# Will this change to a Trainium2 kernel pass its check?

The kernel runs 3 model parts in a row (gemma270, modernb, openelm) on the 8 cores of one Trainium2 chip. It is written with Tile and Bass and kept as a source tree under src/, which a build step joins into one file. The check builds it, runs it in the instruction-level simulator with the race detector on, and compares the outputs with a reference. The source before the change passes.

## The change

~~~diff
--- a/src/common/consts.py
+++ b/src/common/consts.py
@@ -53,7 +53,7 @@
     return pieces
 def gain_columns(core, rows, first, last):
     n = last - first
-    ps = core.arena.bank(7, [n], BF16)
+    ps = core.arena.bank(6, [n], BF16)
     core.nc.tensor.transpose(ps[:, 0:n], rows[0:n], core.tile("ident")[0:n, 0:n])
     core.nc.vector.tensor_copy(core.tile("gains")[:, first:last], ps[:, 0:n])
 def affine(core, out, src, scale, shift):
--- a/src/common/core.py
+++ b/src/common/core.py
@@ -1,4 +1,5 @@
 from src.common.acttable import ActTable
+from src.common.warm import Warm
 class Core:
     def __init__(self, tc, ins, outs, arena, scratch):
         self.tc, self.nc, self.ins, self.outs, self.arena, self.scratch = tc, tc.nc, ins, outs, arena, scratch
@@ -7,6 +8,7 @@
         self.gathered = {}
         self.columns = {}
         self.act = ActTable(self)
+        self.warm = Warm(self)
     def tile(self, name):
         return self.arena.tile(name)
     def tmp(self, tag, shape, dtype, bufs=2):
--- a/src/common/norms.py
+++ b/src/common/norms.py
@@ -20,13 +20,14 @@
     sq = core.tmp(tag, [P, *shape], BF16)
     core.nc.scalar.activation(sq[:], src, ACT.Square)
     return sq
-def rms(core, sums, x, shape, n, eps):
-    column_sums(core, sums, squares(core, x, shape), shape[0])
+def rms(core, sums, x, shape, n, eps, gap=0):
+    last = column_sums(core, sums, squares(core, x, shape), shape[0])
+    core.warm.fill(last, gap)
     return rstd(core, sums, n, eps)
 def rms_scale(core, out, x, gains, sums, n, eps):
     shape = x.shape[1:]
     z = core.tmp("work_a", [P, *shape], F32)
     core.nc.vector.tensor_tensor(z[:], x[:], gains, ALU.mult)
-    r = rms(core, sums, x[:], shape, n, eps)
+    r = rms(core, sums, x[:], shape, n, eps, 800)
     core.nc.vector.tensor_tensor(out[:], z[:], r[:].unsqueeze(1).to_broadcast([P, *shape]), ALU.mult)
 
--- /dev/null
+++ b/src/common/warm.py
@@ -0,0 +1,18 @@
+from src.common.hw import BANK_F32
+from src.common.order import after
+BANK = 7
+COLUMN_NS = 0.5
+class Warm:
+    def __init__(self, core):
+        self.core = core
+        self.out = None
+    def fill(self, last, ns):
+        core = self.core
+        zeros = core.tile("zeros")
+        if self.out is None:
+            self.out = core.arena.bank(BANK, [BANK_F32])
+            core.nc.vector.memset(zeros[:], 0.0)
+        for _ in range(round(ns / COLUMN_NS / BANK_F32)):
+            mm = core.nc.tensor.matmul(self.out[:, 0:BANK_F32], core.tile("ident")[:], zeros[:], start=True, stop=True)
+            after(core, mm, last)
+
--- a/src/gemma270/config.py
+++ b/src/gemma270/config.py
@@ -15,12 +15,12 @@
         self.key_tiles = size // 16
         self.hidden_step = hidden_step
         self.score_banks, self.turn_banks, self.mix_bank = banks["scores"], banks["turn"], banks["mix"]
-        self.out_bank, self.sum_bank = banks["out"], banks["sums"]
-A = Group("A", 0, 64, 4, scores=(4, 5), turn=(0, 7), mix=6, out=3, sums=3)
-B = Group("B", 64, 96, 2, scores=(4, 5, 6, 7), turn=(0, 1), mix=2, out=2, sums=1)
+        self.out_bank, self.sum_bank, self.query_banks = banks["out"], banks["sums"], banks["queries"]
+A = Group("A", 0, 64, 4, scores=(4, 5), turn=(0, 1), mix=6, out=3, sums=3, queries=(6,))
+B = Group("B", 64, 96, 2, scores=(4, 5, 6), turn=(0, 1), mix=2, out=2, sums=1, queries=(6, 2))
 GROUPS = (A, B)
 HIDDEN_BANKS = (0, 1)
-KEY_BANK, VALUE_BANK, QUERY_BANKS = 4, 5, (6, 7)
+KEY_BANK, VALUE_BANK = 4, 5
 G_A, G_QN, G_KN, G_A2, G_M, G_M2 = 0, 10, 14, 18, 28, 38
 def gain_row(ins, name, first, count):
     return ins[f"gemma270_{name}"].rearrange("l (k p) -> (l k) p", p=128), first, count, 1
--- a/src/gemma270/ffn.py
+++ b/src/gemma270/ffn.py
@@ -8,7 +8,7 @@
         self.acc, self.sums = output_bank(core, g)
         self.last = self.product = None
     def add(self):
-        add_normed(self.core, self.g, self.acc, self.sums, G_M2 + 5 * self.i, self.core.tile(f"g{self.i}.eps2{self.g.tag}"))
+        add_normed(self.core, self.g, self.acc, self.sums, self.last, G_M2 + 5 * self.i, self.core.tile(f"g{self.i}.eps2{self.g.tag}"))
     def down(self, f):
         core, s, n = self.core, f"g{self.i}.", self.g.size
         hid, w = core.tile(s + "hid" + self.g.tag), core.stream[f"{s}w_down{f // 4}"]
--- a/src/gemma270/plan.py
+++ b/src/gemma270/plan.py
@@ -2,7 +2,7 @@
 from src.common.hw import BF16, F32, I32
 from src.common.stream import rows_of
 from src.gemma270.config import A, DIM_TILES, GROUPS, HIDDEN_TILES, LAYERS, TOKENS
-STAGES = ["g0.preA", "g0.preB", "g0.attA", "g0.attB", "g0.outA", "g0.outB", "g0.ffnA", "g0.postA", "g1.preA", "g0.ffnB"]
+STAGES = ["g0.preA", "g0.preB", "g0.attA", "g0.outA", "g0.attB", "g0.ffnA", "g0.outB", "g0.postA", "g1.preA", "g0.ffnB"]
 STAGES += ["g1.attA", "g1.preB", "g1.outA", "g1.ffnA", "g1.attB", "g1.postA", "g1.outB", "g1.ffnB", "g1.postB"]
 def buffers():
     n = TOKENS
--- a/src/gemma270/project.py
+++ b/src/gemma270/project.py
@@ -8,11 +8,13 @@
     bank = core.arena.bank(g.out_bank, [DIM_TILES * n])
     own = g.sum_bank == g.out_bank
     return view(bank, DIM_TILES, n), bank[:, DIM_TILES * n : (DIM_TILES + 1) * n] if own else None
-def add_normed(core, g, ps, sums, first_gain, plus=None):
+def add_normed(core, g, ps, sums, last, first_gain, plus=None):
     n, x, v = g.size, core.tile("g.x" + g.tag), core.nc.vector
     shape = [P, DIM_TILES, n]
     sums = core.arena.bank(g.sum_bank, [n])[:, 0:n] if sums is None else sums
-    norms.column_sums(core, sums, norms.squares(core, ps, [DIM_TILES, n]), DIM_TILES)
+    core.warm.fill(last, 500)
+    done = norms.column_sums(core, sums, norms.squares(core, ps, [DIM_TILES, n]), DIM_TILES)
+    core.warm.fill(done, 1500)
     z = core.tmp("work_a", shape, F32)
     v.tensor_tensor(z[:], ps, core.gain_block(first_gain, DIM_TILES, n), ALU.mult)
     r = norms.rstd(core, sums, DIM, EPS, plus=plus)
@@ -23,8 +25,8 @@
     m, w = core.tile(s + "mix" + g.tag), core.stream[s + "w_o"]
     ps, sums = output_bank(core, g)
     for o in range(DIM_TILES):
-        chain(core, ps[:, o, :], [(w[:, 2 * a + e, cols(o)], m[:, e, a, :]) for a in range(4) for e in range(2)])
-    add_normed(core, g, ps, sums, G_A2 + 5 * i)
+        last = chain(core, ps[:, o, :], [(w[:, 2 * a + e, cols(o)], m[:, e, a, :]) for a in range(4) for e in range(2)])
+    add_normed(core, g, ps, sums, last, G_A2 + 5 * i)
     x, h, r, plus = (core.tile(t + g.tag) for t in ("g.x", s + "h2", s + "r2", s + "eps2"))
     core.nc.vector.tensor_tensor(h[:], x[:], core.gain_block(G_M + 5 * i, DIM_TILES, n), ALU.mult)
     sums = core.arena.bank(g.sum_bank, [n])[:, 0:n]
--- a/src/gemma270/qkv.py
+++ b/src/gemma270/qkv.py
@@ -4,7 +4,7 @@
 from src.common.hw import ACT
 from src.common.matmul import chain, cols, project
 from src.common.order import as_written
-from src.gemma270.config import DIM, DIM_TILES, EPS, G_A, G_KN, G_QN, GROUPS, HEAD, KEY_BANK, QUERY_BANKS, VALUE_BANK
+from src.gemma270.config import DIM, DIM_TILES, EPS, G_A, G_KN, G_QN, GROUPS, HEAD, KEY_BANK, VALUE_BANK
 def tables(core, i, kinds="kq"):
     s = f"g{i}."
     cos, sin = core.tile("g.cos"), core.tile("g.sin")
@@ -39,7 +39,7 @@
     heads = 512 // (2 * n)
     c, sn = (core.tile(f"{s}q{x}")[:, :, g.cols] for x in "cs")
     for j, first in enumerate(range(0, 4, heads)):
-        ps = core.arena.bank(QUERY_BANKS[j], [heads * 2 * n])[:, 0 : heads * 2 * n].rearrange("p (h e n) -> p h e n", h=heads, e=2)
+        ps = core.arena.bank(g.query_banks[j], [heads * 2 * n])[:, 0 : heads * 2 * n].rearrange("p (h e n) -> p h e n", h=heads, e=2)
         for a in range(heads):
             for e in range(2):
                 done = project(core, ps[:, a, e, :], core.stream[s + "w_q"], cols(2 * (first + a) + e), h, DIM_TILES)
--- a/src/modernb/attend.py
+++ b/src/modernb/attend.py
@@ -5,20 +5,20 @@
 from src.modernb.config import KEY_TILES, PAIRS
 def scores(core, a):
     q, keys = core.tile("m.q"), core.tile("m.keys")
-    ps = core.arena.bank(a % 4, [512])
+    ps = core.arena.bank(a % 3, [512])
     pick = keys[:, :, a, :].rearrange("p r (j i) -> p j r i", i=16)
     core.nc.tensor.matmul(ps[:, 0:512], q[:, a].rearrange("p s n -> p (s n)"), pick, start=True, stop=False)
     core.nc.tensor.matmul(ps[:, 0:512], core.tile("ident")[:], core.tile("m.mask")[:], start=False, stop=True)
     return ps[:, 0:512]
 def mix(core, a, p):
     nc, vals, out = core.nc, core.tile("m.vals"), core.tile("m.mix")
-    ps = view(core.arena.bank(4 + a % 2, [512], BF16), KEY_TILES, P)
+    ps = view(core.arena.bank(3 + a % 2, [512], BF16), KEY_TILES, P)
     for j in range(KEY_TILES):
         nc.tensor.transpose(ps[:, j, :], p[:, cols(j)], core.tile("ident")[:])
     pt = core.tmp("turned", [P, KEY_TILES, P], BF16)
     copy = nc.vector.tensor_copy if a % 2 else nc.scalar.copy
     copy(pt[:], ps)
-    ps = core.arena.bank(6 + a % 2, [P])
+    ps = core.arena.bank(5 + a % 2, [P])
     chain(core, ps[:, 0:P], [(vals[:, j, cols(a)], pt[:, j, :]) for j in range(KEY_TILES)])
     for half, copy in enumerate((nc.vector.tensor_copy, nc.scalar.copy)):
         rows = slice(64 * half, 64 * half + 64)
--- a/src/modernb/output.py
+++ b/src/modernb/output.py
@@ -4,7 +4,7 @@
 from src.modernb.config import DIM_TILES, TOKENS
 def send(core):
     nc, y, rows = core.nc, core.tile("m.y"), core.tile("m.y_rows")
-    ps = view(core.arena.bank(7, [768], BF16), DIM_TILES, 128)
+    ps = view(core.arena.bank(6, [768], BF16), DIM_TILES, 128)
     for k in range(DIM_TILES):
         nc.tensor.transpose(ps[0:TOKENS, k, :], y[:, k, :], core.tile("ident")[:])
     nc.vector.tensor_copy(rows[:], ps[0:TOKENS].rearrange("p k f -> p (k f)"))
--- a/src/modernb/qkv.py
+++ b/src/modernb/qkv.py
@@ -33,7 +33,7 @@
     nc.gpsimd.memset(q[:], 0.0)
     with as_written(core, "PE"):
         take(core)
-        layer_norm(core, h, core.tile("m.x"), core.tile("m.x"), G_A, (6, 7))
+        layer_norm(core, h, core.tile("m.x"), core.tile("m.x"), G_A, (6, 5))
         a, b, _ = turned(core, 0, w["m.w_k"], h, 1.0)
         nc.vector.tensor_tensor(k[:], a[:], b[:], ALU.add)
         flat = lambda t: t.rearrange("p r k n -> p r (k n)")
--- a/src/openelm/attend.py
+++ b/src/openelm/attend.py
@@ -22,7 +22,7 @@
     pt, pt_new = core.tile("o.pt"), core.tile("o.pt_new")
     own = core.tmp("o_own", [P, SEQS], BF16)
     nc.vector.tensor_scalar(own[0:ROWS], core.tile("owner")[0:ROWS, 0:SEQS], p[:, PAST : PAST + 1], None, ALU.mult)
-    ts = view(core.arena.bank(7, [SLOTS * ROWS]), SLOTS, ROWS)
+    ts = view(core.arena.bank(0, [SLOTS * ROWS]), SLOTS, ROWS)
     for j in range(SLOTS):
         nc.tensor.matmul(ts[0:KEY_PARTS, j, :], p[:, j * KEY_PARTS : (j + 1) * KEY_PARTS], ident, start=True, stop=True)
     nc.vector.tensor_copy(pt[:], ts[0:KEY_PARTS])
--- a/src/openelm/cache.py
+++ b/src/openelm/cache.py
@@ -6,7 +6,7 @@
     return 64 * len(PAIRS[n])
 def key_columns(core, n):
     nc, past, keys = core.nc, core.stream["o.k_past"], core.tile("o.keys")
-    ps = view(core.arena.bank(4 + n % 4, [1024], BF16), SLOTS, KEY_PARTS)
+    ps = view(core.arena.bank(4 + n % 3, [1024], BF16), SLOTS, KEY_PARTS)
     for half, (c, k) in enumerate(PAIRS[n]):
         for j in range(SLOTS):
             out = ps[64 * half : 64 * half + 64, j, :]
--- a/src/openelm/ffn.py
+++ b/src/openelm/ffn.py
@@ -10,7 +10,7 @@
     ex = Exchange(core, [parts], 1)
     first = 0
     for f, m in enumerate(HIDDEN):
-        ps = view(core.arena.bank(4 + f, [2 * ALL_SEQS]), 2, ALL_SEQS)
+        ps = view(core.arena.bank((4, 5, 6, 0)[f], [2 * ALL_SEQS]), 2, ALL_SEQS)
         for j, name in enumerate(("o.w_gate", "o.w_up")):
             chain(core, ps[0:m, j, :], [(w[name][:, k, first : first + m], h[:, k]) for k in range(DIM_TILES)])
         g = core.tmp("act", [P, ALL_SEQS], BF16)
--- a/src/schedule.py
+++ b/src/schedule.py
@@ -18,6 +18,7 @@
         Buf("gains", [88], F32, "load", "end"),
         Buf("ident", [128], BF16, "load", "end"),
         Buf("ones", [128], BF16, "load", "end"),
+        Buf("zeros", [512], BF16, "load", "end"),
         Buf("head_ones", [128], BF16, "load", "end"),
         Buf("turn", [128], BF16, "late", "end"),
         Buf("owner", [4], BF16, "late", "end"),
@@ -80,10 +81,13 @@
     second_layer(core, first)
 def first_layer(core):
     g_attend.attend(core, 0, A)
-    g_attend.attend(core, 0, B)
     g_project.project_out(core, 0, A)
+    ffn = Ffn(core, 0, A).run(0, 8)
+    with behind(core, ffn.last):
+        g_attend.attend(core, 0, B)
+    ffn.run(8, 16)
     g_project.project_out(core, 0, B)
-    Ffn(core, 0, A).run(0, 16).add()
+    ffn.add()
     core.ex = g_qkv.exchange(core, 1)
     g_qkv.tables(core, 1)
     g_qkv.keys_values(core, 1, A, core.ex)
~~~

## Review

The diff reserves PSUM bank 7 for Warm and moves other tiles off it, and it adds a Buf named zeros and reorders STAGES in src/gemma270/plan.py. Which lines of src/ still ask for a bank, and where are STAGES, HIDDEN_BANKS and the Buf stages consumed?

~~~text
$ grep -rnE '\.bank\(|def bank|_banks|_BANKS?\b|STAGES|class Buf|class Arena|layer_norm\(|\.rms\(|rms_scale\(' src
src/modernb/norm.py:4:def layer_norm(core, out, x, xb, first_gain, banks):
src/modernb/norm.py:8:    sums = core.arena.bank(banks[0], [TOKENS])[:, 0:TOKENS]
src/modernb/norm.py:12:    sums = core.arena.bank(banks[1], [TOKENS])[:, 0:TOKENS]
src/modernb/norm.py:13:    norms.rms_scale(core, out, c, core.gain_block(first_gain, DIM_TILES, TOKENS), sums, DIM, EPS)
src/modernb/output.py:7:    ps = view(core.arena.bank(7, [768], BF16), DIM_TILES, 128)
src/modernb/project.py:8:    ps = view(core.arena.bank(0, [384]), DIM_TILES, TOKENS)
src/modernb/project.py:13:    layer_norm(core, core.tile("m.h2"), x1, xb, G_M, (1, 2))
src/modernb/ffn.py:9:        ps = view(core.arena.bank(3 + f % 4, [2 * TOKENS]), 2, TOKENS)
src/modernb/ffn.py:15:    ps = view(core.arena.bank(0, [384]), DIM_TILES, TOKENS)
src/modernb/attend.py:8:    ps = core.arena.bank(a % 4, [512])
src/modernb/attend.py:15:    ps = view(core.arena.bank(4 + a % 2, [512], BF16), KEY_TILES, P)
src/modernb/attend.py:21:    ps = core.arena.bank(6 + a % 2, [P])
src/modernb/load.py:11:    ps = view(core.arena.bank(3, [2 * TOKENS], BF16), 2, TOKENS)
src/modernb/qkv.py:16:    ps = view(core.arena.bank(bank, [384]), DIM_TILES, TOKENS)
src/modernb/qkv.py:24:    ps2 = view(core.arena.bank(bank + 1, [384]), DIM_TILES, TOKENS)
src/modernb/qkv.py:36:        layer_norm(core, h, core.tile("m.x"), core.tile("m.x"), G_A, (6, 7))
src/modernb/qkv.py:41:        ps = core.arena.bank(2, [1024])
src/schedule.py:11:STAGES = ["load"] + g_plan.STAGES[:10] + ["late"] + g_plan.STAGES[10:]
src/schedule.py:12:STAGES += ["o.cache", "m.qkv", "m.att", "m.out", "m.ffn", "o.qkv", "o.att", "o.out", "o.ffn", "end"]
src/schedule.py:113:    arena = Arena(tc, stack, buffers(), STAGES)
src/common/arena.py:4:class Buf:
src/common/arena.py:28:class Arena:
src/common/arena.py:55:    def bank(self, first, shape, dtype=F32, parts=P):
src/common/consts.py:56:    ps = core.arena.bank(7, [n], BF16)
src/common/norms.py:26:def rms_scale(core, out, x, gains, sums, n, eps):
src/gemma270/config.py:17:        self.score_banks, self.turn_banks, self.mix_bank = banks["scores"], banks["turn"], banks["mix"]
src/gemma270/config.py:22:HIDDEN_BANKS = (0, 1)
src/gemma270/config.py:23:KEY_BANK, VALUE_BANK, QUERY_BANKS = 4, 5, (6, 7)
src/gemma270/output.py:12:        ps = view(core.arena.bank(banks[s], [640], BF16), DIM_TILES, 128)
src/gemma270/project.py:8:    bank = core.arena.bank(g.out_bank, [DIM_TILES * n])
src/gemma270/project.py:14:    sums = core.arena.bank(g.sum_bank, [n])[:, 0:n] if sums is None else sums
src/gemma270/project.py:30:    sums = core.arena.bank(g.sum_bank, [n])[:, 0:n]
src/gemma270/plan.py:5:STAGES = ["g0.preA", "g0.preB", "g0.attA", "g0.attB", "g0.outA", "g0.outB", "g0.ffnA", "g0.postA", "g1.preA", "g0.ffnB"]
src/gemma270/plan.py:6:STAGES += ["g1.attA", "g1.preB", "g1.outA", "g1.ffnA", "g1.attB", "g1.postA", "g1.outB", "g1.ffnB", "g1.postB"]
src/gemma270/ffn.py:3:from src.gemma270.config import DIM_TILES, G_M2, HIDDEN_BANKS, HIDDEN_TILES
src/gemma270/ffn.py:22:            ps = core.arena.bank(HIDDEN_BANKS[t // step % 2], [step * 2 * n])[:, 0 : step * 2 * n].rearrange("p (f j n) -> p f j n", f=step, j=2)
src/gemma270/attend.py:21:        ps = core.arena.bank(g.score_banks[core.scores % len(g.score_banks)], [size])
src/gemma270/attend.py:35:        ps = view(core.arena.bank(g.turn_banks[core.turns % 2], [512], BF16), 4, P)
src/gemma270/attend.py:41:    ps = view(core.arena.bank(g.mix_bank, [256]), 2, P)
src/gemma270/load.py:14:        got = view(core.arena.bank(half, [480], BF16), 2 * len(tiles), 80)
(64 lines in all)
~~~

The grep stopped at 40 of 64 lines, so the list of banks is incomplete; it placed Arena and Buf in src/common/arena.py (lines 4, 28, 55), fed by STAGES at src/schedule.py:11 and 113. How does Arena turn a Buf's first and last stage into bytes, and what does bank() do when two tiles take one bank?

~~~text
$ cat -n src/common/arena.py | sed -n '1,75p'
1	from src.common.hw import BANK_BYTES, BANK_F32, BF16, F32, P, width
2	SBUF_BYTES = 207 * 1024
3	SCRATCH_BYTES = 29 * 1024
4	class Buf:
5	    def __init__(self, name, shape, dtype, first, last, parts=P):
6	        self.name, self.shape, self.dtype, self.first, self.last, self.parts = name, list(shape), dtype, first, last, parts
7	        size = width(dtype)
8	        for n in shape:
9	            size *= n
10	        self.bytes = -(-size // 32) * 32
11	        self.offset = None
12	def lay_out(bufs, stages):
13	    order = {s: i for i, s in enumerate(stages)}
14	    top, done = 0, []
15	    for b in sorted(bufs, key=lambda b: -b.bytes):
16	        lo, hi = order[b.first], order[b.last]
17	        assert lo <= hi, b.name
18	        near = sorted((d for d in done if order[d.first] <= hi and order[d.last] >= lo), key=lambda d: d.offset)
19	        at = 0
20	        for d in near:
21	            if at + b.bytes <= d.offset:
22	                break
23	            at = max(at, d.offset + d.bytes)
24	        b.offset = at
25	        done.append(b)
26	        top = max(top, at + b.bytes)
27	    return top
28	class Arena:
29	    def __init__(self, tc, stack, bufs, stages):
30	        self.bufs = {b.name: b for b in bufs}
31	        assert len(self.bufs) == len(bufs)
32	        self.fixed = lay_out(bufs, stages)
33	        self.ring_bytes = (SBUF_BYTES - SCRATCH_BYTES - self.fixed) // 64 * 64
34	        print("bytes: fixed", self.fixed, "ring", self.ring_bytes)
35	        assert self.ring_bytes > 0
36	        self.sbuf = stack.enter_context(tc.sbuf_pool(name="arena", bufs=1))
37	        self.psum = stack.enter_context(tc.psum_pool(name="banks", bufs=1))
38	        self.at = 0
39	        self.count = 0
40	        self.tiles = {}
41	    def tile(self, name):
42	        if name not in self.tiles:
43	            b = self.bufs[name]
44	            self.tiles[name] = self.sbuf.tile([b.parts, *b.shape], b.dtype, name=f"a_{b.name}", tag=f"a_{b.name}", offset=b.offset)
45	        return self.tiles[name]
46	    def chunk(self, name, shape, dtype=BF16, parts=P):
47	        size = width(dtype)
48	        for n in shape:
49	            size *= n
50	        size = -(-size // 64) * 64
51	        if self.at + size > self.ring_bytes:
52	            self.at = 0
53	        at, self.at = self.at, self.at + size
54	        return self.sbuf.tile([parts, *shape], dtype, name=f"w_{name}", tag=f"w_{name}", offset=self.fixed + at)
55	    def bank(self, first, shape, dtype=F32, parts=P):
56	        size = width(dtype)
57	        for n in shape:
58	            size *= n
59	        banks = -(-size // BANK_BYTES)
60	        assert first + banks <= 8
61	        self.count += 1
62	        whole = self.psum.tile([P, banks * BANK_F32 * 4 // width(dtype)], dtype, name=f"b{first}_{self.count}", tag=f"b{first}_{self.count}", offset=first * BANK_BYTES)
63	        return whole
64	def view(tile, *dims, parts=P, start=0):
65	    n = 1
66	    for d in dims:
67	        n *= d
68	    flat = tile[0:parts, start : start + n]
69	    if len(dims) == 1:
70	        return flat
71	    names = "abcd"[: len(dims)]
72	    return flat.rearrange(f"p ({' '.join(names)}) -> p {' '.join(names)}", **dict(zip(names, dims)))
~~~

lay_out in src/common/arena.py:15-24 keeps apart Bufs whose stage intervals overlap and may let others share bytes, and bank() at 55-63 makes a new PSUM tile at a fixed offset on each call. The diff places g0.attB before g0.ffnA, while first_layer now runs Ffn A hidden steps 0 to 8 before attend B. Which Bufs in the plan end or begin in those stages?

~~~text
$ cat -n src/gemma270/plan.py | sed -n '1,80p'
1	from src.common.arena import Buf
2	from src.common.hw import BF16, F32, I32
3	from src.common.stream import rows_of
4	from src.gemma270.config import A, DIM_TILES, GROUPS, HIDDEN_TILES, LAYERS, TOKENS
5	STAGES = ["g0.preA", "g0.preB", "g0.attA", "g0.attB", "g0.outA", "g0.outB", "g0.ffnA", "g0.postA", "g1.preA", "g0.ffnB"]
6	STAGES += ["g1.attA", "g1.preB", "g1.outA", "g1.ffnA", "g1.attB", "g1.postA", "g1.outB", "g1.ffnB", "g1.postB"]
7	def buffers():
8	    n = TOKENS
9	    b = [
10	        Buf("g.x_rows", [2, 640], BF16, "load", "load", parts=80),
11	        Buf("g.turn_rows", [2, 2, 128], BF16, "load", "load", parts=80),
12	        Buf("g.cos", [n], F32, "load", "g1.preA"),
13	        Buf("g.sin", [n], F32, "load", "g1.preA"),
14	        Buf("g.key_pos", [256], I32, "load", "g0.preB"),
15	        Buf("g.mask", [256], BF16, "g0.preB", "g1.attB"),
16	        Buf("g.y", [DIM_TILES, n], BF16, "g1.postA", "m.out"),
17	    ]
18	    for g in GROUPS:
19	        b.append(Buf("g.x" + g.tag, [DIM_TILES, g.size], F32, "load", "g1.post" + g.tag))
20	        b.append(Buf("g.y_rows" + g.tag, [2, 640], BF16, "g1.postA", "m.out", parts=g.size // 2))
21	    for i in range(LAYERS):
22	        for kind in ("qc", "qs", "kc", "ks"):
23	            b.append(Buf(f"g{i}.{kind}", [2, n], F32, f"g{i}.preA" if i == 0 else "g0.ffnA", f"g{i}.preB"))
24	        for g in GROUPS:
25	            s, t, m = f"g{i}.", g.tag, g.size
26	            early = "load" if i == 0 else "g0.ffnA"
27	            end = "ffn" + t
28	            b += [
29	                Buf(s + "h" + t, [DIM_TILES, m], BF16, s + "pre" + t, s + "pre" + ("B" if i == 0 else t)),
30	                Buf(s + "k" + t, [2, m], BF16, s + "pre" + t, s + "att" + t),
31	                Buf(s + "v" + t, [256], BF16, s + "pre" + t, s + "att" + t, parts=m),
32	                Buf(s + "q" + t, [2, g.blocks, 4, 32], BF16, s + "pre" + t, s + "att" + t),
33	                Buf(s + "qsq" + t, [2, g.blocks, 4, 32], BF16, s + "pre" + t, s + "att" + t),
34	                Buf(s + "rq" + t, [g.blocks], F32, s + "att" + t, s + "att" + t),
35	                Buf(s + "keys" + t, [8, 2, m], BF16, early, s + "attB"),
36	                Buf(s + "vals" + t, [g.key_tiles, 256], BF16, early, s + "attB"),
37	                Buf(s + "mix" + t, [2, 4, m], BF16, s + "att" + t, s + "out" + t),
38	                Buf(s + "h2" + t, [DIM_TILES, m], BF16, s + "out" + t, s + end),
39	                Buf(s + "r2" + t, [m], F32, s + "out" + t, s + end),
40	                Buf(s + "eps2" + t, [m], F32, s + "out" + t, f"g{i}.postA" if g is A else "g1.postB" if i else "g1.preB"),
41	                Buf(s + "hid" + t, [HIDDEN_TILES, m], BF16, s + "ffn" + t, s + end),
42	            ]
43	    return b
44	def weights(ins, i):
45	    w = lambda name: ins[f"gemma270_{name}"][i]
46	    s = f"g{i}."
47	    loads = [
48	        (s + "w_k", rows_of(w("w_k"), 5), [5, 256]),
49	        (s + "w_v", rows_of(w("w_v"), 5), [5, 256]),
50	        (s + "w_q", rows_of(w("w_q"), 5), [5, 1024]),
51	        (s + "w_o", rows_of(w("w_o"), 8), [8, 640]),
52	    ]
53	    for c in range(4):
54	        cols = slice(512 * c, 512 * c + 512)
55	        loads.append((f"{s}w_gate{c}", rows_of(w("w_gate")[:, cols], 5), [5, 512]))
56	        loads.append((f"{s}w_up{c}", rows_of(w("w_up")[:, cols], 5), [5, 512]))
57	        loads.append((f"{s}w_down{c}", rows_of(w("w_down")[cols, :], 4), [4, 640]))
58	    return loads
~~~

Plan lines 35-41 show g0.hidA beginning in g0.ffnA, like g1.keys and g1.qc (23, 26, 35), while g0.qB, g0.kB, g0.keysB and g0.valsB end in g0.attB (30-36); under the new STAGES these intervals are disjoint. The hazard is shared bytes while run(0, 8) precedes attend B. What other Bufs and stages does src/schedule.py define, and in which order does it call the gemma parts?

~~~text
$ cat -n src/schedule.py | sed -n '1,80p'
1	from src.common import consts, core as core_module
2	from src.common.arena import Arena, Buf
3	from src.common.hw import BF16, F32
4	from src.common.order import as_written, behind
5	from src.common.stream import Stream
6	from src.gemma270 import attend as g_attend, config as g_config, load as g_load, output as g_output, plan as g_plan, project as g_project, qkv as g_qkv
7	from src.gemma270.config import A, B
8	from src.gemma270.ffn import Ffn
9	from src.modernb import attend as m_attend, config as m_config, ffn as m_ffn, load as m_load, output as m_output, plan as m_plan, project as m_project, qkv as m_qkv
10	from src.openelm import attend as o_attend, cache as o_cache, config as o_config, ffn as o_ffn, output as o_output, plan as o_plan, project as o_project, qkv as o_qkv
11	STAGES = ["load"] + g_plan.STAGES[:10] + ["late"] + g_plan.STAGES[10:]
12	STAGES += ["o.cache", "m.qkv", "m.att", "m.out", "m.ffn", "o.qkv", "o.att", "o.out", "o.ffn", "end"]
13	def buffers():
14	    shared = [
15	        Buf("tables", [132], F32, "load", "late"),
16	        Buf("gain_rows", [128], BF16, "load", "load", parts=18),
17	        Buf("gain_rows2", [128], BF16, "load", "late", parts=70),
18	        Buf("gains", [88], F32, "load", "end"),
19	        Buf("ident", [128], BF16, "load", "end"),
20	        Buf("ones", [128], BF16, "load", "end"),
21	        Buf("head_ones", [128], BF16, "load", "end"),
22	        Buf("turn", [128], BF16, "late", "end"),
23	        Buf("owner", [4], BF16, "late", "end"),
24	        Buf("where", [2], F32, "load", "late"),
25	        Buf("eps", [8], F32, "load", "end"),
26	    ]
27	    return shared + g_plan.buffers() + m_plan.buffers() + o_plan.buffers()
28	def scale_gains(core, parts):
29	    g = core.tile("gains")
30	    for first, count, scale, shift in parts:
31	        consts.affine(core, g[:, first : first + count], g[:, first : first + count], scale, shift)
32	def begin(core):
33	    core.act.want("Exp")
34	    consts.make(core)
35	    g_load.key_positions(core)
36	    m_load.key_positions(core)
37	    x, turn = g_load.loads(core)
38	    gains = core.tile("gain_rows")
39	    for place, src in consts.gain_pieces(0, g_config.early_gains(core.ins)):
40	        core.nc.scalar.dma_start(out=gains[place], in_=src)
41	    consts.where(core)
42	    weights = g_plan.weights(core.ins, 0)
43	    core.stream.run([x, weights[0], turn, *weights[1:4], *late_loads(core)])
44	    g_load.x_to_columns(core)
45	    consts.gain_columns(core, gains, 0, 18)
46	    root = 640.0**0.5
47	    scale_gains(core, [(g_config.G_A, 10, root, root), (g_config.G_KN, 4, 16.0, 0.0)])
48	    g_load.turns_to_columns(core)
49	def late_loads(core):
50	    rows = g_config.late_gains(core.ins) + m_config.gain_rows(core.ins) + o_config.gain_rows(core.ins)
51	    return [(core.tile("gain_rows2"), consts.gain_pieces(18, rows)), m_load.loads(core), consts.table_load(core)]
52	def late_gains(core):
53	    consts.gain_columns(core, core.tile("gain_rows2"), 18, 88)
54	    root = 640.0**0.5
55	    scale_gains(core, [(g_config.G_A2, 30, root, root), (m_config.G_A, 24, 768.0**0.5, 0.0), (o_config.G_M, 12, 1536.0**0.5, 0.0), (o_config.G_KN, 1, 8.0, 0.0)])
56	def late_tables(core):
57	    consts.unpack_tables(core)
58	    m_load.to_columns(core)
59	    m_load.mask(core)
60	def gemma(core):
61	    keys, _ = o_plan.cache(core)
62	    ex = g_qkv.exchange(core, 0)
63	    g_qkv.tables(core, 0, "k")
64	    g_qkv.keys_values(core, 0, A, ex)
65	    sent, matmul = g_qkv.keys_values(core, 0, B, ex)
66	    ex.close()
67	    core.stream.hold(core.tile("g0.keysB"), core.tile("g0.valsB"))
68	    core.stream.run([*g_plan.weights(core.ins, 0)[4:], *g_plan.weights(core.ins, 1), keys, *m_plan.weights(core.ins)])
69	    g_qkv.tables(core, 0, "q")
70	    with behind(core, matmul), as_written(core, "PE"):
71	        _, turned = g_qkv.queries(core, 0, A)
72	        last = g_qkv.queries(core, 0, B)
73	    with behind(core, turned, sent):
74	        g_load.mask(core)
75	    with behind(core, *last, sent):
76	        late_gains(core)
77	    first = first_layer(core)
78	    with behind(core, first.last, first.product):
79	        late_tables(core)
80	    second_layer(core, first)
~~~

Plan lines 35-41 leave the order of execution open, which src/schedule.py decides; the diff's hunk changes first_layer and shows the call of second_layer. Which calls precede attend B?

~~~text
$ cat -n src/schedule.py | sed -n '80,150p'
80	    second_layer(core, first)
81	def first_layer(core):
82	    g_attend.attend(core, 0, A)
83	    g_attend.attend(core, 0, B)
84	    g_project.project_out(core, 0, A)
85	    g_project.project_out(core, 0, B)
86	    Ffn(core, 0, A).run(0, 16).add()
87	    core.ex = g_qkv.exchange(core, 1)
88	    g_qkv.tables(core, 1)
89	    g_qkv.keys_values(core, 1, A, core.ex)
90	    g_qkv.queries(core, 1, A)
91	    return Ffn(core, 0, B).run(0, 16)
92	def second_layer(core, before):
93	    before.add()
94	    with behind(core, before.last):
95	        g_attend.attend(core, 1, A)
96	    g_qkv.keys_values(core, 1, B, core.ex)
97	    core.ex.close()
98	    g_project.project_out(core, 1, A)
99	    g_qkv.queries(core, 1, B)
100	    ffn = Ffn(core, 1, A).run(0, 16)
101	    with behind(core, ffn.last):
102	        g_attend.attend(core, 1, B)
103	    ffn.add()
104	    g_output.finish(core, A)
105	    g_project.project_out(core, 1, B)
106	    ffn = Ffn(core, 1, B).run(0, 16)
107	    with behind(core, ffn.product):
108	        g_output.send(core, A, (4, 5))
109	    ffn.add()
110	    g_output.finish(core, B)
111	    g_output.store(core, A)
112	def run(tc, stack, ins, outs):
113	    arena = Arena(tc, stack, buffers(), STAGES)
114	    scratch = stack.enter_context(tc.sbuf_pool(name="scratch", bufs=2))
115	    core = core_module.Core(tc, ins, outs, arena, scratch)
116	    core.stream = Stream(core)
117	    begin(core)
118	    gemma(core)
119	    weights = o_plan.weights(core.ins)
120	    last = m_qkv.qkv(core)
121	    with behind(core, *last):
122	        for n in range(5):
123	            o_cache.key_columns(core, n)
124	    core.stream.hold(core.tile("m.keys"), core.tile("m.vals"))
125	    core.stream.run([*o_plan.cache(core)[1:], *weights])
126	    m_attend.attend(core)
127	    g_output.send(core, B, (0, 1))
128	    m_project.project_out(core)
129	    m_ffn.ffn(core)
130	    o_cache.value_rows(core)
131	    o_qkv.take(core)
132	    o_qkv.qkv(core)
133	    m_output.send(core)
134	    core.nc.gpsimd.memset(core.tile("o.q")[:], 0.0)
135	    o_qkv.place(core)
136	    o_attend.attend(core)
137	    o_project.project_out(core)
138	    g_output.store(core, B)
139	    m_output.store(core)
140	    o_ffn.ffn(core)
141	    o_output.finish(core)
~~~

Lines 81-91 show the old first_layer ending attend B before any Ffn A step, whereas the diff puts attend B between run(0, 8) and run(8, 16), so g0.hidA and g0.keysB live together. Which sizes and stages do the other Bufs have, and which constants set the shapes?

~~~text
$ grep -rnE 'Buf\(f?["'"'"'][^g]|Buf\([^"f]|blocks =|_TILES(, [A-Z_]+)* = |^(TOKENS|HEAD|DIM|LAYERS|SLOTS|ROWS|SEQS|ALL_SEQS|PAST|P|KEY_PARTS)\b.*=|Group\(|bufs\.|HIDDEN = |b \+=|\(Buf' src
src/modernb/config.py:1:TOKENS = 64
src/modernb/config.py:2:DIM = 768
src/modernb/config.py:3:DIM_TILES = 6
src/modernb/config.py:5:HIDDEN_TILES = 9
src/modernb/config.py:6:KEY_TILES = 4
src/modernb/plan.py:8:        Buf("m.turn_rows", [2, 4, 32], BF16, "late", "late", parts=n),
src/modernb/plan.py:9:        Buf("m.turn_raw", [2, 32], BF16, "load", "late", parts=n),
src/modernb/plan.py:10:        Buf("m.cos", [n], F32, "late", "m.qkv"),
src/modernb/plan.py:11:        Buf("m.sin", [n], F32, "late", "m.qkv"),
src/modernb/plan.py:12:        Buf("m.key_pos", [512], I32, "load", "late"),
src/modernb/plan.py:13:        Buf("m.gap", [512], F32, "late", "late"),
src/modernb/plan.py:14:        Buf("m.mask", [512], BF16, "late", "m.att"),
src/modernb/plan.py:15:        Buf("m.x", [DIM_TILES, n], BF16, "m.qkv", "m.out"),
src/modernb/plan.py:16:        Buf("m.x1", [DIM_TILES, n], F32, "m.out", "m.ffn"),
src/modernb/plan.py:17:        Buf("m.xb", [DIM_TILES, n], BF16, "m.out", "m.out"),
src/modernb/plan.py:18:        Buf("m.h", [DIM_TILES, n], BF16, "m.qkv", "m.qkv"),
src/modernb/plan.py:19:        Buf("m.k", [DIM_TILES, n], BF16, "m.qkv", "m.att"),
src/modernb/plan.py:20:        Buf("m.v", [768], BF16, "m.qkv", "m.att", parts=n),
src/modernb/plan.py:21:        Buf("m.q", [DIM_TILES, 2, n], BF16, "m.qkv", "m.att"),
src/modernb/plan.py:22:        Buf("m.keys", [8, DIM_TILES, n], BF16, "g1.ffnB", "m.att"),
src/modernb/plan.py:23:        Buf("m.vals", [4, 768], BF16, "g1.ffnB", "m.att"),
src/modernb/plan.py:24:        Buf("m.mix", [DIM_TILES, n], BF16, "m.att", "m.out"),
src/modernb/plan.py:25:        Buf("m.h2", [DIM_TILES, n], BF16, "m.out", "m.ffn"),
src/modernb/plan.py:26:        Buf("m.hid", [HIDDEN_TILES, n], BF16, "m.ffn", "m.ffn"),
src/modernb/plan.py:27:        Buf("m.y", [DIM_TILES, n], BF16, "m.ffn", "end"),
src/modernb/plan.py:28:        Buf("m.y_rows", [768], BF16, "m.ffn", "end", parts=n),
src/schedule.py:15:        Buf("tables", [132], F32, "load", "late"),
src/schedule.py:19:        Buf("ident", [128], BF16, "load", "end"),
src/schedule.py:20:        Buf("ones", [128], BF16, "load", "end"),
src/schedule.py:21:        Buf("head_ones", [128], BF16, "load", "end"),
src/schedule.py:22:        Buf("turn", [128], BF16, "late", "end"),
src/schedule.py:23:        Buf("owner", [4], BF16, "late", "end"),
src/schedule.py:24:        Buf("where", [2], F32, "load", "late"),
src/schedule.py:25:        Buf("eps", [8], F32, "load", "end"),
src/common/hw.py:4:P = 128
src/gemma270/config.py:1:LAYERS = 2
src/gemma270/config.py:2:DIM_TILES = 5
src/gemma270/config.py:3:DIM = 640
src/gemma270/config.py:5:HEAD = 256
src/gemma270/config.py:6:HIDDEN_TILES = 16
(93 lines in all)
~~~

The grep gave 40 of 93 lines: m.keys and m.vals begin in g1.ffnB, HIDDEN_TILES is 16 in src/gemma270/config.py, and no openelm line appeared. From plan lines 35 and 41, g0.keysB has 8*2*96*2 = 3072 bytes if B's size is 96, and g0.hidA 16*64*2 = 2048. Which openelm Bufs, named by schedule.py line 10, live through g0.attB and g0.ffnA and could shift them?

~~~text
$ cat -n src/openelm/plan.py | sed -n '1,60p'
1	from src.common import tokens
2	from src.common.arena import Buf
3	from src.common.hw import BF16, F32
4	from src.common.stream import rows_of
5	from src.openelm.config import ALL_SEQS, COUPLES, DIM_TILES, PAST, ROWS, SEQS
6	def buffers():
7	    return [
8	        Buf("o.keys", [COUPLES, PAST + 1], BF16, "o.cache", "o.att"),
9	        Buf("o.vals", [COUPLES, 8, 128], BF16, "m.ffn", "o.att", parts=120),
10	        Buf("o.x", [6, SEQS], F32, "o.qkv", "o.out"),
11	        Buf("o.h", [DIM_TILES, SEQS], BF16, "o.qkv", "o.qkv"),
12	        Buf("o.qk", [8, SEQS], BF16, "o.qkv", "o.att"),
13	        Buf("o.q", [COUPLES * ROWS], BF16, "o.qkv", "o.att"),
14	        Buf("o.v", [256], BF16, "o.qkv", "o.att", parts=SEQS),
15	        Buf("o.p", [PAST + 1], BF16, "o.att", "o.att", parts=ROWS),
16	        Buf("o.pt", [8, ROWS], BF16, "o.att", "o.att", parts=120),
17	        Buf("o.pt_new", [ROWS], BF16, "o.att", "o.att", parts=SEQS),
18	        Buf("o.mix_x", [4, SEQS], BF16, "o.att", "o.out"),
19	        Buf("o.mix_y", [4, SEQS], BF16, "o.att", "o.out", parts=64),
20	        Buf("o.x2", [DIM_TILES * SEQS], F32, "o.out", "o.ffn"),
21	        Buf("o.h2", [DIM_TILES * SEQS], BF16, "o.out", "o.ffn"),
22	        Buf("o.x2_all", [8, DIM_TILES * SEQS], F32, "o.out", "end"),
23	        Buf("o.h2_all", [8, DIM_TILES * SEQS], BF16, "o.out", "o.ffn"),
24	        Buf("o.hid", [4, ALL_SEQS], BF16, "o.ffn", "o.ffn"),
25	        Buf("o.part", [DIM_TILES * ALL_SEQS], BF16, "o.ffn", "end"),
26	        Buf("o.parts", [8, DIM_TILES * ALL_SEQS], BF16, "o.ffn", "end"),
27	        Buf("o.y", [DIM_TILES, ALL_SEQS], BF16, "end", "end"),
28	        Buf("o.y_rows", [1536], BF16, "end", "end", parts=ALL_SEQS),
29	    ]
30	def cache(core):
31	    own = lambda n: tokens.own(core, core.ins[f"openelm_{n}"].rearrange("(c r) k (p j) e -> r p c k (j e)", r=8, j=8))
32	    return [(f"o.{n}", [((slice(0, 120), c), own(n)[:, c]) for c in range(3)], [3, 3, 512], 120) for n in ("k_past", "v_past")]
33	def weights(ins):
34	    w = lambda name: ins[f"openelm_{name}"][:, :]
35	    heads = w("w_o").rearrange("(k g e) n -> k e g n", k=3, g=4)
36	    down = w("w_down")
37	    low, high = slice(0, 64), slice(64, 128)
38	    return [
39	        ("o.w_q", rows_of(w("w_q"), 12), [12, 768]),
40	        ("o.w_k", rows_of(w("w_k"), 12), [12, 192]),
41	        ("o.w_v", rows_of(w("w_v"), 12), [12, 192]),
42	        ("o.w_ox", [((low,), heads[0]), ((high,), heads[1])], [4, 1536]),
43	        ("o.w_oy", [((low,), heads[2])], [4, 1536]),
44	        ("o.w_gate", rows_of(w("w_gate"), 12), [12, 448]),
45	        ("o.w_up", rows_of(w("w_up"), 12), [12, 448]),
46	        ("o.w_down", [((slice(0, 128), slice(0, 3)), rows_of(down[0:384], 3)), ((low, 3), down[384:448])], [4, 1536]),
47	    ]
~~~

For the same hazard, src/common/arena.py lines 44 and 54 pass explicit offsets to pool.tile. Which files and lines of the Tile pages in docs/ say what happens when a new tile is placed on bytes of an older tile that still has later readers?

~~~text
$ grep -rnE 'overlap|offset=|released|[Dd]eadlock|stale' docs
(library or docs, not printed)
~~~

No openelm Buf starts before o.cache, so by arena.py 15-24 g0.keysB (load to attB) lands at 0, g0.valsB at 3072; g0.hidB (ffnB) at 0 pushes g1.keysB to 3072. Then g0.hidA (ffnA) fits at 0-2048, inside g0.keysB's 0-3072. Which instructions of the diff's run(0, 8) write g0.hidA, and what is ffn.last?

~~~text
$ cat -n src/gemma270/ffn.py | sed -n '1,50p'
1	from src.common.hw import ACT, ALU, BF16, F32, P
2	from src.common.matmul import cols, project
3	from src.gemma270.config import DIM_TILES, G_M2, HIDDEN_BANKS, HIDDEN_TILES
4	from src.gemma270.project import add_normed, output_bank
5	class Ffn:
6	    def __init__(self, core, i, g):
7	        self.core, self.i, self.g = core, i, g
8	        self.acc, self.sums = output_bank(core, g)
9	        self.last = self.product = None
10	    def add(self):
11	        add_normed(self.core, self.g, self.acc, self.sums, G_M2 + 5 * self.i, self.core.tile(f"g{self.i}.eps2{self.g.tag}"))
12	    def down(self, f):
13	        core, s, n = self.core, f"g{self.i}.", self.g.size
14	        hid, w = core.tile(s + "hid" + self.g.tag), core.stream[f"{s}w_down{f // 4}"]
15	        for o in range(DIM_TILES):
16	            start, stop = f == 0 and o == 0, f == HIDDEN_TILES - 1
17	            self.last = core.nc.tensor.matmul(self.acc[:, o, :], w[:, f % 4, cols(o)], hid[:, f, :], start=start, stop=stop, skip_group_check=True)
18	    def run(self, first, last):
19	        core, s, n, step = self.core, f"g{self.i}.", self.g.size, self.g.hidden_step
20	        h, hid, r = (core.tile(s + t + self.g.tag) for t in ("h2", "hid", "r2"))
21	        for t in range(first, last, step):
22	            ps = core.arena.bank(HIDDEN_BANKS[t // step % 2], [step * 2 * n])[:, 0 : step * 2 * n].rearrange("p (f j n) -> p f j n", f=step, j=2)
23	            for f in range(step):
24	                c, at = (t + f) // 4, cols((t + f) % 4)
25	                project(core, ps[:, f, 0, :], core.stream[f"{s}w_gate{c}"], at, h, DIM_TILES)
26	                project(core, ps[:, f, 1, :], core.stream[f"{s}w_up{c}"], at, h, DIM_TILES)
27	            a = core.tmp("act", [P, step, n], BF16)
28	            gate = core.tmp("gate", [P, step, n], F32)
29	            core.nc.vector.tensor_tensor(gate[:], ps[:, :, 0, :], r[:].unsqueeze(1).to_broadcast([P, step, n]), ALU.mult)
30	            core.act(a[:], gate[:], ACT.Gelu_apprx_tanh)
31	            self.product = core.nc.vector.tensor_tensor(hid[:, t : t + step, :], a[:], ps[:, :, 1, :], ALU.mult)
32	            for f in range(t - step, t):
33	                if f >= 0:
34	                    self.down(f)
35	        if last == HIDDEN_TILES:
36	            for f in range(HIDDEN_TILES - step, HIDDEN_TILES):
37	                self.down(f)
38	        return self
~~~

ffn.py:31 writes g0.hidA with nc.vector.tensor_tensor in steps of hidden_step; line 17 makes last a PE matmul reading g0.hidA, set within run(0, 8). The diff then puts attend B behind ffn.last. Does attend in src/gemma270/attend.py, named by the first grep, read g0.keysB, and through which tile access?

~~~text
$ cat -n src/gemma270/attend.py | sed -n '1,60p'
1	from src.common import softmax
2	from src.common.arena import view
3	from src.common.hw import BF16, P
4	from src.common.matmul import chain
5	from src.gemma270.config import A, B
6	from src.gemma270.qkv import row_scales
7	BANK_KEYS = 512
8	def key_tile(j):
9	    return (A, j) if j < A.key_tiles else (B, j - A.key_tiles)
10	def scores(core, i, g, b):
11	    s = f"g{i}."
12	    q = core.tile(s + "q" + g.tag)[:, :, b - g.first_block]
13	    n = 256 * (b + 1)
14	    out = []
15	    for first in range(0, n, BANK_KEYS):
16	        size = min(BANK_KEYS, n - first)
17	        masked = first + size == n
18	        owner, j = key_tile(first // P)
19	        keys = core.tile(s + "keys" + owner.tag)
20	        pick = lambda e: keys[:, :, e, 16 * j : 16 * j + size // 8].rearrange("p r (j i) -> p j r i", i=16)
21	        ps = core.arena.bank(g.score_banks[core.scores % len(g.score_banks)], [size])
22	        core.scores += 1
23	        for e in range(2):
24	            core.nc.tensor.matmul(ps[:, 0:size], q[:, e].rearrange("p h q -> p (h q)"), pick(e), start=e == 0, stop=e == 1 and not masked)
25	        if masked:
26	            core.nc.tensor.matmul(ps[:, size - 256 : size], core.tile("ident")[:], core.tile("g.mask")[:], start=False, stop=True)
27	        out.append(ps[:, 0:size])
28	    return out
29	def mix(core, i, g, b, p):
30	    nc, s = core.nc, f"g{i}."
31	    tiles = 2 * (b + 1)
32	    pt = core.tmp("turned", [P, 10, P], BF16)
33	    for first in range(0, tiles, 4):
34	        size = min(4, tiles - first)
35	        ps = view(core.arena.bank(g.turn_banks[core.turns % 2], [512], BF16), 4, P)
36	        for j in range(size):
37	            nc.tensor.transpose(ps[:, j, :], p[:, (first + j) * P : (first + j + 1) * P], core.tile("ident")[:])
38	        copy = nc.vector.tensor_copy if core.turns % 2 else nc.scalar.copy
39	        copy(pt[:, first : first + size, :], ps[:, 0:size, :])
40	        core.turns += 1
41	    ps = view(core.arena.bank(g.mix_bank, [256]), 2, P)
42	    for e in range(2):
43	        pairs = []
44	        for j in range(tiles):
45	            owner, t = key_tile(j)
46	            pairs.append((core.tile(s + "vals" + owner.tag)[:, t, e * P : (e + 1) * P], pt[:, j, :]))
47	        chain(core, ps[:, e, :], pairs)
48	    first = 32 * (b - g.first_block)
49	    out = core.tile(s + "mix" + g.tag)[:, :, :, first : first + 32]
50	    copy = nc.vector.tensor_copy if b % 2 else nc.scalar.copy
51	    copy(out, ps.rearrange("p e (h q) -> p e h q", h=4))
52	def attend(core, i, g):
53	    row_scales(core, i, g)
54	    core.turns = core.scores = 0
55	    waiting = None
56	    rq = core.tile(f"g{i}.rq{g.tag}")
57	    for b in range(g.first_block, g.first_block + g.blocks):
58	        parts = scores(core, i, g, b)
59	        p = core.tmp("probs", [P, 1280], BF16)
60	        outs = [p[:, BANK_KEYS * c : BANK_KEYS * c + x.shape[1]] for c, x in enumerate(parts)]
~~~

attend.py:15-24 reads keys of owner B when first is 512: blocks from first_block on, b = 2 giving n = 768 if B starts after two blocks, so g0.keysB is read by PE matmuls after g0.hidA exists. docs/SKILL.md:167 and 169 named offset tiles and the words Deadlock detected. Which lines of docs/ say what such a placement waits for?

~~~text
$ grep -rnE 'Deadlock detected|pool\.tile\(.*offset=|[^_]offset=[N0-9a-z].*(tile|byte)|same bytes|older tile|earlier tile|(read|use)s? (of )?(a|the) (old|released)|later tile|tile.*(is|was) (freed|released)' docs/trainium-docs/programming-models
(library or docs, not printed)
~~~

The lines show that offset tiles may overlap, that Tile makes a tile's first write wait for tiles written earlier on the bytes, and that some patterns stop the compile; the grep pointed to 02-tile.md lines 48 to 62. Does the rule let the new tile's write wait for readers of g0.keysB that come after it in the program, or does it treat such a late read in another way?

~~~text
$ cat -n docs/trainium-docs/programming-models/02-tile.md | sed -n '44,70p'
(library or docs, not printed)
~~~

The page says, of tiles placed with offset=, that the first write to such a tile waits for the last use of every tile that was written there before it (02-tile.md line 48), so g0.hidA waits for the late reads of g0.keysB. The openelm users of bank 7, column_sums' return and the body of behind were not read and stay open. Does the build find this cycle?

## Verdict

1. The change runs Ffn A steps 0 to 8 before attend B, places attend B behind ffn.last, and leaves bank 7 to Warm.
2. Before, schedule.py 82-86 finished attend B before any write of g0.hidA, so g0.attB ending before g0.ffnA was true. The new STAGES still keep that order, but execution does not.
3. Placement (arena.py 15-24, plan.py 35-41): g0.keysB, 8*2*96*2 = 3072 bytes, load to g0.attB, lies at 0. g0.hidB, 16*96*2 = 3072, g0.ffnB, also lies at 0 and pushes g1.keysB (g0.ffnA to g1.attB) to 3072. g0.hidA, 16*64*2 = 2048, g0.ffnA, meets nothing at 0 and takes 0 to 2048. The modernb and openelm plans show no Buf that shifts this; zeros, 1024 bytes, is placed later.
4. The first hid write (ffn.py 31) must wait for the last use of g0.keysB (02-tile.md 48). Attend B reads it afterwards (attend.py 18-24).
5. Attend B stands behind ffn.last, the matmul at ffn.py 17 that reads g0.hidA. Thus hid waits for attend B, and attend B waits for hid: a cycle. This weighs most and fires as a deadlock, likely at build.
6. PSUM during the interleaving: Ffn A holds bank 3 and shares 0 and 1; attend B uses 4, 5, 6, 0, 1, 2, so bank 3 is not taken. Bank 7 in openelm and the orders of Warm's matmuls stay open and weigh less.

Forecast: deadlock.

## The check

~~~text
tile_stack_gemma270_modernb_openelm.py: 42 modules, 1426 lines
E   concourse.bass_interp.DeadlockException: Deadlock detected!
E   Tile w_o.v_past_3270 (needed by I-4622, InstRemoteWaitInc from src/common/stream.py:16) is waiting for a slot of tag 'w_o.v_past' (without tag= or offset=, a tile's tag is its name) of pool 'arena' (bufs=1); live tiles on the bytes of that tag's free slots: w_g1.w_down0_473, w_g1.w_up0_468.
E   Tile w_g1.w_gate3_508 (needed by I-4567, InstRemoteWaitInc from src/common/stream.py:16) is waiting for a slot of tag 'w_g1.w_gate3' (without tag= or offset=, a tile's tag is its name) of pool 'arena' (bufs=1); live tiles on the bytes of that tag's free slots: w_g0.w_o_159.
E   Tile a_g0.hidA_849 (needed by I-896, InstTensorTensor from src/gemma270/ffn.py:31) is waiting for a slot of tag 'a_g0.hidA' (without tag= or offset=, a tile's tag is its name) of pool 'arena' (bufs=1); live tiles on the bytes of that tag's free slots: a_g0.keysB_236.
E   If tiles on the same bytes must be live at the same time, give one of them other bytes, for example with offset= or a larger ring window.
Core 0 deadlocked waiting for tile slot w_o.v_past_3270 (space=SB, bytes=1179648, tag=Some("w_o.v_past_arena_95")) in I-4622
Core 0 deadlocked waiting for tile slot w_g1.w_gate3_508 (space=SB, bytes=655360, tag=Some("w_g1.w_gate3_arena_95")) in I-4567
Core 0 deadlocked waiting for tile slot a_g0.hidA_849 (space=SB, bytes=262144, tag=Some("a_g0.hidA_arena_95")) in I-896
Core 0 deadlocked waiting for tile slot a_g0.hidA_849 (space=SB, bytes=262144, tag=Some("a_g0.hidA_arena_95")) in I-942
(cores stuck: [0]; every core's waits and its program are in check.log)
1 failed
~~~

## Finding the cause

The message names g0.hidA waiting at ffn.py:31 for g0.keysB to end, which is the predicted cycle, and also w_g1.w_gate3 waiting on g0.w_o in the ring. Which fixed and ring bytes did this build print, and what does the log say of g0.keysB?

~~~text
$ grep -rnE '^bytes|bytes: fixed|keysB_236|hidA_849|rqB|w_g0\.w_o_159' check.log
1:WARNING: tile_critical section (traced at src/common/stream.py:16) still waits and drains, because done= leaves out a_g0.keysB_236, a_g0.valsB_237
26522:Core 0 deadlocked waiting for tile slot a_g0.hidA_849 (space=SB, bytes=262144, tag=Some("a_g0.hidA_arena_95")) in instruction I-896
26523:Core 0 deadlocked waiting for tile slot a_g0.hidA_849 (space=SB, bytes=262144, tag=Some("a_g0.hidA_arena_95")) in instruction I-942
26646:I-162:  SP DMACopy out=[sym_ap(w_g0.w_o_159)] in=[sym_ap(gemma270_w_o)] queue=qSPDynamicHW mode=Copy oob_is_err=True cce_op=AluOpType.bypass single_packet=False ant_dge_precooked=True  update:S[load5]+=16 layer=timed_kernel
26677:I-384:  SP NoOp in=[sym_ap(a_g0.keysB_236), sym_ap(a_g0.valsB_237)]  layer=timed_kernel
26849:E   Tile w_g1.w_gate3_508 (needed by I-4567, InstRemoteWaitInc from src/common/stream.py:16) is waiting for a slot of tag 'w_g1.w_gate3' (without tag= or offset=, a tile's tag is its name) of pool 'arena' (bufs=1); live tiles on the bytes of that tag's free slots: w_g0.w_o_159.
26850:E   Tile a_g0.hidA_849 (needed by I-896, InstTensorTensor from src/gemma270/ffn.py:31) is waiting for a slot of tag 'a_g0.hidA' (without tag= or offset=, a tile's tag is its name) of pool 'arena' (bufs=1); live tiles on the bytes of that tag's free slots: a_g0.keysB_236.
26853:WARNING  concourse:_compat.py:1116 tile_critical section (traced at src/common/stream.py:16) still waits and drains, because done= leaves out a_g0.keysB_236, a_g0.valsB_237
~~~

The log shows I-896 and I-942 waiting for g0.hidA, whose bytes g0.keysB holds, and a NoOp, I-384, with g0.keysB and g0.valsB as inputs; the listing holds no fixed or ring bytes. Who takes g1.keysB, where are exchange, behind, after, as_written and column_sums defined, and who else calls bank 7?

~~~text
$ grep -rnE 'class Exchange|def (exchange|after|behind|as_written|column_sums|chain|project|rstd)\b|Exchange\(|core\.ex\b|norms\.rms\(|[^_.]rms\(|openelm.*bank|bank\((4 \+ |7|\()' src
src/modernb/qkv.py:32:    ex = Exchange(core, [keys, vals], 2)
src/schedule.py:91:    core.ex = g_qkv.exchange(core, 1)
src/schedule.py:93:    g_qkv.keys_values(core, 1, A, core.ex)
src/schedule.py:100:    g_qkv.keys_values(core, 1, B, core.ex)
src/schedule.py:101:    core.ex.close()
src/common/order.py:5:def after(core, later, *earlier):
src/common/order.py:9:def as_written(core, *engines):
src/common/order.py:13:def behind(core, *earlier):
src/common/matmul.py:1:def chain(core, out, pairs, start=True, stop=True):
src/common/matmul.py:6:def project(core, out, weight, cols, act, tiles):
src/common/exchange.py:3:class Exchange:
src/common/norms.py:2:def column_sums(core, out, src, tiles, ones=None):
src/common/norms.py:7:def rstd(core, sums, n, eps, tag="rstd", bufs=2, out=None, plus=None):
src/common/norms.py:23:def rms(core, sums, x, shape, n, eps, gap=0):
src/common/norms.py:31:    r = rms(core, sums, x[:], shape, n, eps, 800)
src/gemma270/output.py:20:    ex = Exchange(core, [whole], 1)
src/gemma270/qkv.py:15:def exchange(core, i):
src/gemma270/qkv.py:16:    return Exchange(core, [core.tile(f"g{i}.{t}{g.tag}") for g in GROUPS for t in ("keys", "vals")], 4)
src/openelm/project.py:14:    ex = Exchange(core, alls, 2)
src/openelm/project.py:23:    r = norms.rms(core, core.arena.bank(2, [SEQS])[:, 0:SEQS], x2, [DIM_TILES, SEQS], DIM, EPS)
src/openelm/ffn.py:10:    ex = Exchange(core, [parts], 1)
src/openelm/ffn.py:13:        ps = view(core.arena.bank((4, 5, 6, 0)[f], [2 * ALL_SEQS]), 2, ALL_SEQS)
src/openelm/cache.py:9:    ps = view(core.arena.bank(4 + n % 3, [1024], BF16), SLOTS, KEY_PARTS)
src/openelm/qkv.py:11:    r = norms.rms(core, core.arena.bank(0, [SEQS])[:, 0:SEQS], x[:], [HALF_TILES, SEQS], 768, EPS)
~~~

The grep shows no literal bank(7 in src/ now, places Exchange in src/common/exchange.py, order helpers in src/common/order.py and column_sums in norms.py, and gives g1.keysB to exchange at gemma270/qkv.py:16. How does Exchange make a receiver's bytes free before another core writes into them?

~~~text
$ cat -n src/common/exchange.py | sed -n '1,60p'
1	from contextlib import ExitStack
2	from src.common.hw import ALL_CORES
3	class Exchange:
4	    def __init__(self, core, outs, sems):
5	        self.stack = ExitStack()
6	        self.cc = self.stack.enter_context(core.tc.collective(replica_groups=ALL_CORES, shared_outs=[o[:] for o in outs], sems=sems))
7	        self.slot = 0
8	    def gather(self, dst, src, pattern, whole, **sizes):
9	        sem = self.cc.sems[self.slot]
10	        self.slot += 1
11	        inc = self.cc.remote_dma_broadcast_einops(dst, src, remote_sem=sem, repeat=pattern, sizes=sizes or None)
12	        self.cc.wait_inc(sem, inc, acquire=[whole[:]])
13	        return self.cc.last_trigger
14	    def close(self):
15	        self.stack.close()
~~~

The schedule enters behind(core, ffn.last) around attend B, and the diff's Warm.fill passes last to after, both in order.py (lines 5 and 13). Are the instructions inside behind tied to ffn.last by a wait, and does after accept the values that Warm passes?

~~~text
$ cat -n src/common/order.py | sed -n '1,50p'
1	from contextlib import ExitStack, contextmanager
2	from concourse import mybir
3	def ins_of(x):
4	    return getattr(x, "ins", x)
5	def after(core, later, *earlier):
6	    info = mybir.DependencyInfo(mybir.DependencyClass.NoSync, mybir.DependencyReason.DATA)
7	    for e in earlier:
8	        core.tc.add_manual_dep(ins_of(later), ins_of(e).name, info, reason="order set by hand")
9	def as_written(core, *engines):
10	    names = {"PE": mybir.EngineType.PE, "DVE": mybir.EngineType.DVE, "ACT": mybir.EngineType.Activation, "Pool": mybir.EngineType.Pool, "SP": mybir.EngineType.SP}
11	    return core.tc.manual_schedule(engines={names[e] for e in engines})
12	@contextmanager
13	def behind(core, *earlier):
14	    with ExitStack() as stack:
15	        for e in earlier:
16	            stack.enter_context(core.tc.issue_after(ins_of(e)))
17	        yield
~~~

Warm.fill in the diff takes the result of column_sums as last in rms and in add_normed's second call, and norms.py line 2 holds that function. Does column_sums return an instruction?

~~~text
$ cat -n src/common/norms.py | sed -n '1,34p'
1	from src.common.hw import ACT, ALU, BF16, F32, P
2	def column_sums(core, out, src, tiles, ones=None):
3	    ones = core.tile("ones") if ones is None else ones
4	    for k in range(tiles):
5	        done = core.nc.tensor.matmul(out, ones[:], src[:, k, :], start=k == 0, stop=k == tiles - 1)
6	    return done
7	def rstd(core, sums, n, eps, tag="rstd", bufs=2, out=None, plus=None):
8	    parts, size = sums.shape
9	    log = core.tmp("rstd_ln", [P, size], F32, bufs)
10	    if out is None:
11	        out = core.tmp(tag, [P, size], F32, bufs)
12	    if plus is None:
13	        core.act(log[0:parts], sums, ACT.Ln, bias=core.eps(n * eps)[0:parts])
14	    else:
15	        core.nc.vector.tensor_tensor(log[0:parts], sums, plus[:], ALU.add)
16	        core.act(log[0:parts], log[0:parts], ACT.Ln)
17	    core.act(out[0:parts], log[0:parts], ACT.Exp, scale=-0.5)
18	    return out
19	def squares(core, src, shape, tag="sq"):
20	    sq = core.tmp(tag, [P, *shape], BF16)
21	    core.nc.scalar.activation(sq[:], src, ACT.Square)
22	    return sq
23	def rms(core, sums, x, shape, n, eps, gap=0):
24	    last = column_sums(core, sums, squares(core, x, shape), shape[0])
25	    core.warm.fill(last, gap)
26	    return rstd(core, sums, n, eps)
27	def rms_scale(core, out, x, gains, sums, n, eps):
28	    shape = x.shape[1:]
29	    z = core.tmp("work_a", [P, *shape], F32)
30	    core.nc.vector.tensor_tensor(z[:], x[:], gains, ALU.mult)
31	    r = rms(core, sums, x[:], shape, n, eps, 800)
32	    core.nc.vector.tensor_tensor(out[:], z[:], r[:].unsqueeze(1).to_broadcast([P, *shape]), ALU.mult)
~~~

column_sums returns its last PE matmul (norms.py 5-6), after adds a NoSync dependency, and exchange.py leaves readiness to tc.collective, whose body these lines do not show. For the cure, the PSUM side should hold as well: which banks do the openelm files take beside the diff's bank 0 for ts and for the last hidden part?

~~~text
$ grep -rnE 'bank\(|fill\(|as_written|behind' src/openelm
src/openelm/output.py:9:    total = core.arena.bank(0, [288])
src/openelm/output.py:17:        ps = view(core.arena.bank(1 + half, [768], BF16), 6, 128)
src/openelm/project.py:15:    ps = view(core.arena.bank(1, [36]), DIM_TILES, SEQS)
src/openelm/project.py:23:    r = norms.rms(core, core.arena.bank(2, [SEQS])[:, 0:SEQS], x2, [DIM_TILES, SEQS], DIM, EPS)
src/openelm/ffn.py:13:        ps = view(core.arena.bank((4, 5, 6, 0)[f], [2 * ALL_SEQS]), 2, ALL_SEQS)
src/openelm/ffn.py:20:    ps = view(core.arena.bank(3, [DIM_TILES * ALL_SEQS]), DIM_TILES, ALL_SEQS)
src/openelm/cache.py:9:    ps = view(core.arena.bank(4 + n % 3, [1024], BF16), SLOTS, KEY_PARTS)
src/openelm/attend.py:14:    ps = core.arena.bank(5, [1024])
src/openelm/attend.py:25:    ts = view(core.arena.bank(0, [SLOTS * ROWS]), SLOTS, ROWS)
src/openelm/attend.py:29:    new = core.arena.bank(4, [ROWS])
src/openelm/attend.py:35:    ps = view(core.arena.bank(3, [COUPLES * 8]), COUPLES, 8)
src/openelm/qkv.py:11:    r = norms.rms(core, core.arena.bank(0, [SEQS])[:, 0:SEQS], x[:], [HALF_TILES, SEQS], 768, EPS)
src/openelm/qkv.py:22:    ps = view(core.arena.bank(1, [24]), 8, SEQS)
src/openelm/qkv.py:28:    vs = core.arena.bank(2, [192])
src/openelm/qkv.py:38:    sums = core.arena.bank(3, [24])
src/openelm/qkv.py:44:    turned = core.arena.bank(4, [24])
~~~

In the grep the openelm files take banks 0 to 6 and no bank 7, and the output, attend and qkv uses of bank 0 are separate bank tiles. The message still points at g0.hidA on g0.keysB's bytes. Does widening the stage interval of g0.hidA to g0.attB let the kernel build and pass?

The message says g0.hidA (I-896, ffn.py:31) waits for a slot whose bytes g0.keysB holds. The change's first_layer runs Ffn A steps 0 to 8, then attend B behind ffn.last, so g0.hidA is written while g0.keysB still has readers (gemma270/attend.py:19-24). STAGES puts g0.attB before g0.ffnA, and plan.py:41 starts g0.hidA in g0.ffnA, so lay_out (arena.py:16-24) sees no overlap with g0.keysB, which ends in g0.attB, and places both at 0. The write waits for the last read of g0.keysB, attend B stands behind ffn.last, and ffn.last (ffn.py:17) reads g0.hidA. The waits on w_g1.w_gate3 and w_o.v_past, held by w_g0.w_o and layer 1 weights, likely follow from this stop, since g0.w_o is still needed by project_out B after attend B.

~~~diff
--- a/src/gemma270/plan.py
+++ b/src/gemma270/plan.py
@@ -38,7 +38,7 @@
                 Buf(s + "h2" + t, [DIM_TILES, m], BF16, s + "out" + t, s + end),
                 Buf(s + "r2" + t, [m], F32, s + "out" + t, s + end),
                 Buf(s + "eps2" + t, [m], F32, s + "out" + t, f"g{i}.postA" if g is A else "g1.postB" if i else "g1.preB"),
-                Buf(s + "hid" + t, [HIDDEN_TILES, m], BF16, s + "ffn" + t, s + end),
+                Buf(s + "hid" + t, [HIDDEN_TILES, m], BF16, s + ("attB" if i == 0 and g is A else "ffn" + t), s + end),
             ]
     return b
 def weights(ins, i):
~~~

The build likely no longer stops at I-896, because g0.hidA now meets g0.keysB, g0.valsB and g0.rqB in g0.attB and gets bytes of its own. The waits on the ring likely vanish with it, and the check likely passes with the interleaving and Warm unchanged.

~~~text
tile_stack_gemma270_modernb_openelm.py: 42 modules, 1426 lines
Relative error of output 0 in the simulator: 5.274e-03
Relative error of output 1 in the simulator: 6.055e-03
Relative error of output 2 in the simulator: 6.312e-03
1 passed
~~~

## Why

The change's first_layer in src/schedule.py runs Ffn A steps 0 to 8, then attend B behind ffn.last, while plan.py ended g0.keysB in g0.attB and began g0.hidA in the later stage g0.ffnA. lay_out in arena.py therefore saw disjoint intervals and let them share bytes. The build stopped with g0.hidA's write at ffn.py:31 waiting for bytes held by g0.keysB, which attend B still had to read, while attend B stood behind a matmul that reads g0.hidA. Starting g0.hidA in g0.attB, the patch's one edit, let the check pass; the runs do not isolate behind's share in the cycle.

In these runs, sharing bytes failed where first_layer put g0.hidA's writes before attend B's reads of g0.keysB, and the kernel passed where those reads came first or the two stage intervals overlapped.

Read before the verdict: src/common/arena.py:1-75, src/gemma270/plan.py:1-80, src/schedule.py:1-80, src/schedule.py:80-150, src/openelm/plan.py:1-60, src/gemma270/ffn.py:1-50, src/gemma270/attend.py:1-60, docs/trainium-docs/programming-models/02-tile.md:44-70.
